# Will this change to a Trainium2 kernel pass its check?

The kernel runs 3 model parts in a row (whispd, granmoe, helium) on the 8 cores of one Trainium2 chip. It is written with Tile and Bass and kept as a source tree under src/, which a build step joins into one file. The check builds it, runs it in the instruction-level simulator with the race detector on, and compares the outputs with a reference. The source before the change passes.

## The change

~~~diff
--- a/src/schedule.py
+++ b/src/schedule.py
@@ -37,31 +37,38 @@
     norms.normalize(k)
     cross_kv.turned(k, 0, index)
     cross_kv.lifted(k, 0)
-    for i in range(cross_kv.OWN):
-        if i + 1 < cross_kv.OWN:
-            cross_kv.turned(k, i + 1, index)
-            cross_kv.lifted(k, i + 1)
-        cross_kv.products(k, i, index)
+    for i in range(4):
+        cross_kv.turned(k, i + 1, index)
+        cross_kv.lifted(k, i + 1)
+        cross_kv.product_keys(k, i, index)
+        cross_kv.product_values(k, i, index)
         cross_kv.copies(k, i)
         if i == 2:
             norms.turn_in(k)
-        if i == 4:
+        if i == 3:
             wait(k, k.pe, ("vec.qkv", 48), ("ln_a.hi", 3))
             qkv.seed(k)
             biases.emit(k, 1)
-        if i in (3, 5):
-            cross_kv.piece(k, i // 4)
+    cross_kv.piece(k, 0)
     qkv.emit(k, index)
     self_attn.scores(k)
+    cross_kv.product_keys(k, 4, index)
     self_attn.maxima(k)
     self_attn.shift(k)
+    cross_kv.product_values(k, 4, index)
     self_attn.mix(k)
+    cross_kv.turned(k, 5, index)
     self_attn.turned(k)
     out_proj.gather(k, "heads", t.mix_t, t.mix_all, ("self.dve", 7))
+    cross_kv.lifted(k, 5)
+    cross_kv.copies(k, 4)
+    cross_kv.product_keys(k, 5, index)
+    cross_kv.product_values(k, 5, index)
+    cross_kv.copies(k, 5)
+    cross_kv.piece(k, 1)
     out_proj.seed_x(k, index)
     norms.other_gains(k)
     cross_q.seed(k)
-    warm.spin(k, 14)
     out_proj.project(k, "heads", index, "wo", 2, t.mix_all)
     norms.before_cross(k)
     cross_q.emit(k, index)
--- a/src/whispd/cross_kv.py
+++ b/src/whispd/cross_kv.py
@@ -17,16 +17,19 @@
     t = k.t
     wait(k, k.act, ("kv.turned", i + 1), ("kv.pv", max(i - 1, 0)))
     k.act.copy(out=t.mem_t[:, i % 2], in_=k.pb[7][:, 0:768].rearrange("p (c r) -> p c r", c=6)).then_inc(k.sem("kv.mem_t"), 1)
-def products(k, i, index):
+def product_keys(k, i, index):
     t, ps, mem_t = k.t, k.ps[5 + i % 2], k.t.mem_t[:, i % 2]
     if i == 0:
         need(k, k.pe, index, "wck.0")
-        need(k, k.pe, index, "wcv.0")
         wait(k, k.pe, ("bias.dve", 3))
     wait(k, k.pe, ("kv.keys", max(2 * i - 2, 0)), ("kv.mem_t", i + 1))
     for n, (out, cols) in enumerate(pair_and_third(ps, 128)):
         last = chain(k.pe, out, [(t.wck[:, c, cols], mem_t[:, c, :]) for c in range(6)], opens=n == 0)
     last.then_inc(k.sem("kv.pk"), 1)
+def product_values(k, i, index):
+    t, mem_t = k.t, k.t.mem_t[:, i % 2]
+    if i == 0:
+        need(k, k.pe, index, "wcv.0")
     wait(k, k.pe, ("kv.vals", max(i - 1, 0)))
     chain(k.pe, k.ps[i % 2][:, 0:192], [(mem_t[:, c, :], t.wcv[:, c, :]) for c in range(6)], opens=True).then_inc(k.sem("kv.pv"), 1)
 def copies(k, i):
--- a/src/whispd/out_proj.py
+++ b/src/whispd/out_proj.py
@@ -7,7 +7,7 @@
 HALVES = ((0, 0, 512), (1, 512, 768))
 def seed_x(k, index):
     need(k, k.pe, index, "x")
-    wait(k, k.pe, ("vec.cross", 64))
+    wait(k, k.pe, ("vec.cross", 64), ("kv.vals", 6))
     x = k.t.x[:].rearrange("q p d -> q (p d)")
     for bank, lo, hi in HALVES:
         out = k.ps[bank][0:ROWS, 0 : hi - lo]
~~~

## Review

The change splits the cross key and value products, moves most of rounds 4 and 5 among and past the self-attention steps and drops a warm.spin. Which steps does src/schedule.py place before and after this region, and which modules does it call there?

~~~text
$ cat -n src/schedule.py | sed -n '1,80p'
1	from src.common import consts, exchange, stream, tables, vectors, warm
2	from src.common.order import wait
3	from src.granmoe import combine, experts
4	from src.granmoe import loads as granmoe_loads
5	from src.granmoe import tokens as granmoe_tokens
6	from src.helium import attend, cache, output
7	from src.helium import loads as helium_loads
8	from src.helium import qkv as helium_qkv
9	from src.helium import tokens as helium_tokens
10	from src.whispd import biases, cross_attn, cross_kv, cross_q, handover, loads, mlp, norms, out_proj, qkv, self_attn
11	def emit(k):
12	    early, late = granmoe_loads.weights(k)
13	    every = loads.weights(k) + early + helium_loads.cached_keys(k) + late + helium_loads.weights(k)
14	    index = {load.name: i for i, load in enumerate(every)}
15	    enter(k, every)
16	    whispd(k, index)
17	    granmoe(k, index)
18	    helium(k, index)
19	    settle(k)
20	def enter(k, every):
21	    vectors.fetch(k, k.sp, "kv", loads.group(k, "kv"))
22	    stream.issue(k, every)
23	    tables.logs(k)
24	    k.locate()
25	    consts.emit(k)
26	    exchange.meet(k)
27	    for name in ("gain", "qkv", "cross", "mlp"):
28	        vectors.fetch(k, k.pool, name, loads.group(k, name))
29	    vectors.fetch(k, k.pool, "granmoe", granmoe_loads.vectors(k))
30	    vectors.fetch(k, k.pool, "helium", helium_loads.vectors(k))
31	def whispd(k, index):
32	    t = k.t
33	    k.pe.wait_ge(k.sem("consts.pool"), 1)
34	    wait(k, k.pe, ("vec.kv", 32), ("consts.dve", 2))
35	    norms.statistics(k, index)
36	    biases.emit(k, 0)
37	    norms.normalize(k)
38	    cross_kv.turned(k, 0, index)
39	    cross_kv.lifted(k, 0)
40	    for i in range(cross_kv.OWN):
41	        if i + 1 < cross_kv.OWN:
42	            cross_kv.turned(k, i + 1, index)
43	            cross_kv.lifted(k, i + 1)
44	        cross_kv.products(k, i, index)
45	        cross_kv.copies(k, i)
46	        if i == 2:
47	            norms.turn_in(k)
48	        if i == 4:
49	            wait(k, k.pe, ("vec.qkv", 48), ("ln_a.hi", 3))
50	            qkv.seed(k)
51	            biases.emit(k, 1)
52	        if i in (3, 5):
53	            cross_kv.piece(k, i // 4)
54	    qkv.emit(k, index)
55	    self_attn.scores(k)
56	    self_attn.maxima(k)
57	    self_attn.shift(k)
58	    self_attn.mix(k)
59	    self_attn.turned(k)
60	    out_proj.gather(k, "heads", t.mix_t, t.mix_all, ("self.dve", 7))
61	    out_proj.seed_x(k, index)
62	    norms.other_gains(k)
63	    cross_q.seed(k)
64	    warm.spin(k, 14)
65	    out_proj.project(k, "heads", index, "wo", 2, t.mix_all)
66	    norms.before_cross(k)
67	    cross_q.emit(k, index)
68	    out_proj.seed_bias(k)
69	    cross_attn.emit(k)
70	    cross_attn.finish(k)
71	    out_proj.gather(k, "heads2", t.mix_t2, t.mix_all2, ("cross.mix_t", 1))
72	    mlp.seed(k)
73	    warm.spin(k, 18, bank=3)
74	    consts.emit_folds(k)
75	    out_proj.project(k, "heads2", index, "wco", 6, t.mix_all2)
76	    norms.before_mlp(k)
77	    tables.gelu(k)
78	    mlp.up(k, index)
79	    mlp.quarter(k)
80	    tables.logs(k)
~~~

Lines 31 to 80 place qkv, self_attn, out_proj, norms and cross_q around the moved rounds; the helper modules are imported on lines 1 to 10. Which engines, banks and semaphores do the steps of src/whispd/cross_kv.py use?

~~~text
$ cat -n src/whispd/cross_kv.py | sed -n '1,80p'
1	from src.common import exchange
2	from src.common.matmul import chain
3	from src.common.order import wait
4	from src.common.stream import need
5	from src.common.transpose import turn
6	from src.whispd import biases
7	from src.whispd.config import E, HEADS
8	from src.whispd.qkv import pair_and_third
9	OWN = 6
10	PIECES = ((0, 4), (4, 6))
11	def turned(k, i, index):
12	    t = k.t
13	    need(k, k.pe, index, f"mem.{(0, 1, 1, 3, 3, 3)[i]}")
14	    wait(k, k.pe, ("kv.mem_t", i))
15	    turn(k.pe, [(k.pb[7][:, c * 128 : c * 128 + 128], t.mem[:, i, c:768:6]) for c in range(6)], t.ident).then_inc(k.sem("kv.turned"), 1)
16	def lifted(k, i):
17	    t = k.t
18	    wait(k, k.act, ("kv.turned", i + 1), ("kv.pv", max(i - 1, 0)))
19	    k.act.copy(out=t.mem_t[:, i % 2], in_=k.pb[7][:, 0:768].rearrange("p (c r) -> p c r", c=6)).then_inc(k.sem("kv.mem_t"), 1)
20	def products(k, i, index):
21	    t, ps, mem_t = k.t, k.ps[5 + i % 2], k.t.mem_t[:, i % 2]
22	    if i == 0:
23	        need(k, k.pe, index, "wck.0")
24	        need(k, k.pe, index, "wcv.0")
25	        wait(k, k.pe, ("bias.dve", 3))
26	    wait(k, k.pe, ("kv.keys", max(2 * i - 2, 0)), ("kv.mem_t", i + 1))
27	    for n, (out, cols) in enumerate(pair_and_third(ps, 128)):
28	        last = chain(k.pe, out, [(t.wck[:, c, cols], mem_t[:, c, :]) for c in range(6)], opens=n == 0)
29	    last.then_inc(k.sem("kv.pk"), 1)
30	    wait(k, k.pe, ("kv.vals", max(i - 1, 0)))
31	    chain(k.pe, k.ps[i % 2][:, 0:192], [(mem_t[:, c, :], t.wcv[:, c, :]) for c in range(6)], opens=True).then_inc(k.sem("kv.pv"), 1)
32	def copies(k, i):
33	    t = k.t
34	    wait(k, k.dve, ("kv.pk", i + 1))
35	    biases.keys_out(k, t.keys_c[0:E, i], k.ps[5 + i % 2], 0, 128, k.sem("kv.keys"))
36	    wait(k, k.act, ("kv.pv", i + 1))
37	    by_head = k.ps[i % 2][:, 0:192].rearrange("r (h e) -> r h e", h=HEADS)
38	    k.act.copy(out=t.values_c[:, i, :, 0:E], in_=by_head).then_inc(k.sem("kv.vals"), 1)
39	def piece(k, n):
40	    t, (lo, hi) = k.t, PIECES[n]
41	    wait(k, k.pool, ("kv.keys", 2 * hi), ("kv.vals", hi))
42	    flat = lambda ap: ap.rearrange("p i h e -> p (i h e)")
43	    exchange.across_halves(k, f"kv.in{n}", [
44	        (flat(t.keys_c[0:E, OWN + lo : OWN + hi]), flat(t.keys_c[0:E, lo:hi])),
45	        (flat(t.values_c[:, OWN + lo : OWN + hi]), flat(t.values_c[:, lo:hi])),
46	    ])
~~~

The earlier lines put five self_attn steps directly among the moved rounds. Which engines, PSUM banks and semaphores does src/whispd/self_attn.py use, and do its matmuls touch the banks of cross_kv?

~~~text
$ cat -n src/whispd/self_attn.py | sed -n '1,80p'
1	from src.common import softmax
2	from src.common.kinds import ds
3	from src.common.matmul import chain
4	from src.common.order import wait
5	from src.common.transpose import turn
6	from src.whispd.config import E, HEADS, ROWS, SCALE, WIDE
7	SHIFTED = (4, 2)
8	def scores(k):
9	    t, ps, pe = k.t, k.ps, k.pe
10	    ident = t.ident[0:ROWS, 0:ROWS]
11	    wait(k, pe, ("consts.pool", 5), ("qkv.act", 2), ("qkv.dve", 2))
12	    for bank, heads in ((4, (0, 1)), (2, (2,))):
13	        n = len(heads)
14	        wide = t.mask[:, ds(k.at.pe_mask, 192)].rearrange("q (o r) -> q o r", o=1).broadcast_to([ROWS, n, 192])
15	        chain(pe, ps[bank][0:ROWS, 0 : n * 192].rearrange("q (h r) -> q h r", h=n), [(ident, wide)], opens=True)
16	        for i, h in enumerate(heads):
17	            last = chain(pe, ps[bank][0:ROWS, i * 192 : i * 192 + 192], [(t.queries[0:E, h, :], t.keys[0:E, h, :])])
18	        last.then_inc(k.sem("self.pe"), 1)
19	def maxima(k):
20	    t, ps, pe = k.t, k.ps, k.pe
21	    done, dve = k.sem("self.pe"), k.sem("self.dve")
22	    k.dve.wait_ge(done, 1)
23	    softmax.negated_max(k.dve, t.neg[:, 0:2], ps[4][0:ROWS, 0:384].rearrange("q (h r) -> q h r", h=2)).then_inc(dve, 1)
24	    k.dve.wait_ge(done, 2)
25	    softmax.negated_max(k.dve, t.neg[:, 2:3], ps[2][0:ROWS, 0:192]).then_inc(dve, 1)
26	    wait(k, pe, ("qkv.act", 3), ("self.dve", 2))
27	    for h in range(HEADS):
28	        last = softmax.max_row(pe, ps[3][E : E + 1, h * 96 : h * 96 + 96], t.neg[:, h : h + 1], t.ident)
29	    last.then_inc(done, 1)
30	    k.act.wait_ge(done, 3)
31	    k.act.copy(out=t.queries[E : E + 1], in_=ps[3][E : E + 1, 0:288].rearrange("e (h q) -> e h q", h=3)).then_inc(k.sem("self.act"), 1)
32	def shift(k):
33	    t, ps, pe = k.t, k.ps, k.pe
34	    done = k.sem("self.pe")
35	    strip = t.mask_t[:].rearrange("r j q -> r (j q)")
36	    for j, bank in enumerate(SHIFTED):
37	        hidden = strip[:, ds(k.at.pe_mask + 96 * j, 96)].rearrange("r (o q) -> r o q", o=1).broadcast_to([ROWS, HEADS, 96])
38	        chain(pe, ps[bank][0:ROWS, 0:288].rearrange("r (h q) -> r h q", h=3), [(t.ident[0:ROWS, 0:ROWS], hidden)], opens=True)
39	    wait(k, pe, ("self.act", 1))
40	    for j, bank in enumerate(SHIFTED):
41	        for h in range(HEADS):
42	            last = chain(pe, ps[bank][0:ROWS, h * 96 : h * 96 + 96], [(t.keys[:, h, j * 96 : j * 96 + 96], t.queries[:, h, :])])
43	        last.then_inc(done, 1)
44	        k.act.wait_ge(done, 4 + j)
45	        softmax.weights(k.act, t.probs[:, j, :], ps[bank][0:ROWS, 0:288], SCALE).then_inc(k.sem("self.act"), 1)
46	def mix(k):
47	    t, ps, pe = k.t, k.ps, k.pe
48	    done = k.sem("self.pe")
49	    wait(k, pe, ("consts.dve", 3))
50	    for j in range(2):
51	        wait(k, pe, ("self.act", 2 + j))
52	        for h in range(HEADS):
53	            last = chain(pe, ps[3][0:ROWS, h * WIDE : h * WIDE + WIDE], [(t.probs[:, j, h * 96 : h * 96 + 96], t.values[:, j, h, :])], opens=j == 0 and h == 0)
54	    last.then_inc(done, 1)
55	    k.dve.wait_ge(done, 6)
56	    mixed = ps[3][0:ROWS, 0 : HEADS * WIDE].rearrange("q (h e) -> q h e", h=HEADS)
57	    softmax.divide(k.dve, t.mixed[:].rearrange("q (h e) -> q h e", h=HEADS), mixed, t.inverse[:], k.sem("self.dve"), 2, t.v_bias[0:ROWS, 1, :])
58	def turned(k):
59	    t, done = k.t, k.sem("self.pe")
60	    wait(k, k.pe, ("self.dve", 6))
61	    turn(k.pe, [(k.pb[4][0:32, j * 96 : j * 96 + 96], t.mixed[:, j:192:6]) for j in range(6)], t.ident).then_inc(done, 1)
62	    k.dve.wait_ge(done, 7)
63	    k.dve.tensor_copy(out=t.mix_t[:], in_=k.pb[4][0:32, 0:576]).then_inc(k.sem("self.dve"), 1)
~~~

The schedule calls qkv.seed at round 3 instead of 4 and qkv.emit ahead of the products of rounds 4 and 5. Which banks and waits does src/whispd/qkv.py use?

~~~text
$ cat -n src/whispd/qkv.py | sed -n '1,80p'
1	from src.common.kinds import ds
2	from src.common.matmul import chain, row
3	from src.common.order import wait
4	from src.common.stream import need
5	from src.whispd import biases
6	from src.whispd.config import B_Q, E, ROWS
7	def pair_and_third(bank, n):
8	    return ((bank[:, 0:n], slice(0, 2 * E)), (bank[0:E, n : 2 * n], slice(2 * E, 3 * E)))
9	def seed(k):
10	    wait(k, k.pe, ("vec.qkv", 48), ("consts.dve", 2))
11	    for i, (out, cols) in enumerate(pair_and_third(k.ps[4], 192)):
12	        row(k.pe, out, k.t.rows[0:1, B_Q + cols.start : B_Q + cols.stop], k.t.ones[0:1, 0:192], opens=i == 0)
13	def emit(k, index):
14	    t, ps, pe = k.t, k.ps, k.pe
15	    done = k.sem("qkv.pe")
16	    wait(k, pe, ("ln_a.lo", 3), ("ln_a.hi", 3))
17	    for bank, name in ((4, "wq"), (2, "wk")):
18	        need(k, pe, index, name + ".0")
19	        for i, (out, cols) in enumerate(pair_and_third(ps[bank], 192)):
20	            last = chain(pe, out, [(getattr(t, name)[:, c, cols], t.h_t[:, c, :]) for c in range(6)], opens=bank == 2 and i == 0)
21	        last.then_inc(done, 1)
22	    need(k, pe, index, "wv.0")
23	    wait(k, pe, ("bias.dve", 6))
24	    for j in range(2):
25	        last = chain(pe, ps[3][0:ROWS, j * 192 : j * 192 + 192], [(t.h_t[:, c, j * 96 : j * 96 + 96], t.wv[:, c, :]) for c in range(6)], opens=j == 0)
26	    last.then_inc(done, 1)
27	    copies(k)
28	def copies(k):
29	    t, ps, act, dve = k.t, k.ps, k.sem("qkv.act"), k.sem("qkv.dve")
30	    k.act.wait_ge(k.sem("qkv.pe"), 1)
31	    mine = ds(k.at.act_rows, 96)
32	    both = ps[4][0:E, 0:384].rearrange("e (h q) -> e h q", h=2)
33	    k.act.copy(out=t.queries[0:E, 0:3:2, :], in_=both[:, :, mine]).then_inc(act, 1)
34	    k.act.copy(out=t.queries[0:E, 1, :], in_=ps[4][E : 2 * E, mine]).then_inc(act, 1)
35	    wait(k, k.dve, ("qkv.pe", 2), ("bias.dve", 6))
36	    biases.keys_out(k, t.keys[0:E], ps[2], 1, 192, dve)
37	    k.act.wait_ge(k.sem("qkv.pe"), 3)
38	    k.act.copy(out=t.values[:, :, :, 0:E], in_=ps[3][0:ROWS, 0:384].rearrange("r (j h e) -> r j h e", j=2, h=3)).then_inc(act, 1)
~~~

The change adds a wait on kv.vals 6 to seed_x in src/whispd/out_proj.py. Which banks do seed_x, gather and project use, and which waits stand on each engine there?

~~~text
$ cat -n src/whispd/out_proj.py | sed -n '1,80p'
1	from src.common import exchange
2	from src.common.kinds import ds
3	from src.common.matmul import chain, row
4	from src.common.order import wait
5	from src.common.stream import need
6	from src.whispd.config import B_CO, B_O, ROWS
7	HALVES = ((0, 0, 512), (1, 512, 768))
8	def seed_x(k, index):
9	    need(k, k.pe, index, "x")
10	    wait(k, k.pe, ("vec.cross", 64))
11	    x = k.t.x[:].rearrange("q p d -> q (p d)")
12	    for bank, lo, hi in HALVES:
13	        out = k.ps[bank][0:ROWS, 0 : hi - lo]
14	        chain(k.pe, out, [(k.t.ident[0:ROWS, 0:ROWS], x[:, ds(k.at.pe_half + lo, hi - lo)])], opens=True)
15	        row(k.pe, out, k.t.ones[0:1, 0:96], k.t.rows[0:1, B_O + lo : B_O + hi])
16	def seed_bias(k):
17	    wait(k, k.pe, ("vec.mlp", 80), ("ln_c.dve", 5), ("ln_c.act", 3))
18	    for bank, lo, hi in HALVES:
19	        row(k.pe, k.ps[bank][0:ROWS, 0 : hi - lo], k.t.ones[0:1, 0:96], k.t.rows[0:1, B_CO + lo : B_CO + hi])
20	def gather(k, name, src, out, after):
21	    wait(k, k.pool, after)
22	    exchange.within_half(k, name, lambda g, member: (out[32 * g : 32 * g + 32].rearrange("p j q -> p (j q)"), src[:]))
23	def project(k, name, index, weights, pieces, mixed):
24	    w = getattr(k.t, weights)
25	    for i in range(max(pieces - 3, 0), pieces):
26	        need(k, k.pe, index, f"{weights}.{i}")
27	    exchange.landed(k, k.pe, name, 32)
28	    for bank, lo, hi in HALVES:
29	        chain(k.pe, k.ps[bank][0:ROWS, 0 : hi - lo], [(mixed[:, j, :], w[:, j, lo:hi]) for j in range(6)]).then_inc(k.sem(name + ".pe"), 1)
30	def residual(k, name):
31	    return [(k.ps[bank][0:ROWS, 0 : hi - lo], lo, [(name + ".pe", bank + 1)]) for bank, lo, hi in HALVES]
~~~

Hazards so far: banks 0, 1, 5, 6, 7 and slots of mem_t, the order of exchanges on Pool, early biases.emit, and weight memory reused before rounds 4 and 5. Which loads wait on which kv or qkv counts in src/whispd/loads.py?

~~~text
$ cat -n src/whispd/loads.py | sed -n '1,80p'
1	from src.common.stream import Load
2	from src.common.vectors import as_row, by_partition
3	from src.whispd import config as c
4	GAINS = {"g_a": c.GAIN_A, "b_a": c.BIAS_A, "g_c": c.GAIN_C, "b_c": c.BIAS_C, "g_m": c.GAIN_M, "b_m": c.BIAS_M}
5	ROWS = {"b_q": c.B_Q, "b_k": c.B_K, "b_v": c.B_V, "b_o": c.B_O, "b_ck": c.B_CK, "b_cv": c.B_CV, "b_cq": c.B_CQ, "b_co": c.B_CO, "b_up": c.B_UP, "b_down": c.B_DOWN}
6	def vector(k, name):
7	    src = k.ins["whispd_" + name]
8	    if name in GAINS:
9	        return k.t.gains_in[:, GAINS[name] : GAINS[name] + 6], by_partition(src[:], 6)
10	    return k.t.rows[0:1, ROWS[name] : ROWS[name] + src.shape[0]], as_row(src[:])
11	GROUPS = {
12	    "gain": ("g_a", "b_a"),
13	    "kv": ("b_ck", "b_cv"),
14	    "qkv": ("b_q", "b_k", "b_v"),
15	    "cross": ("b_o", "g_c", "b_c", "b_cq"),
16	    "mlp": ("b_co", "g_m", "b_m", "b_up", "b_down"),
17	}
18	def group(k, name):
19	    return [vector(k, v) for v in GROUPS[name]]
20	def _rows(k, dst, name, pieces=1, after=(), trickle=False):
21	    w, src, n = getattr(k.t, dst), k.ins["whispd_" + name].rearrange("(p c) n -> p c n", c=6), 6 // pieces
22	    return [Load(f"{dst}.{i}", w[:, n * i : n * i + n, :], src[:, n * i : n * i + n, :], after if i == 0 else (), trickle) for i in range(pieces)]
23	def weights(k):
24	    mem = k.ins["whispd_mem"].rearrange("(p i) d -> p i d", p=128)
25	    down = k.ins["whispd_w_down"].rearrange("(m p) n -> p m n", p=128)
26	    mem = [Load(f"mem.{a}", k.t.mem[:, a:b, :], mem[:, a:b, :]) for a, b in ((0, 1), (1, 3), (3, 6))]
27	    heads = (("heads", 32), ("heads.left", 32))
28	    return [
29	        Load("x", k.t.x[:], k.ins["whispd_x"].rearrange("(p r) d -> r p d", p=2)),
30	        mem[0],
31	        *_rows(k, "wck", "w_ck"),
32	        *_rows(k, "wcv", "w_cv"),
33	        *mem[1:],
34	        *_rows(k, "wq", "w_q"),
35	        *_rows(k, "wk", "w_k"),
36	        *_rows(k, "wv", "w_v"),
37	        *_rows(k, "wo", "w_o", 2),
38	        *_rows(k, "wcq", "w_cq"),
39	        *_rows(k, "wco", "w_co", 6, trickle=True),
40	        *_rows(k, "wup", "w_up", 6, trickle=True),
41	        *[Load(f"wdown.{i}", k.t.wdown[:, 3 * i : 3 * i + 3, :], down[:, 3 * i : 3 * i + 3, :], heads if i == 0 else ()) for i in range(2)],
42	    ]
~~~

The product_keys step of round 0 waits on bias.dve 3 and copies calls biases.keys_out, while biases.emit 1 moves to round 3. Which bank does biases.emit write, and how many increments does keys_out make?

~~~text
$ cat -n src/whispd/biases.py | sed -n '1,60p'
1	from src.common.kinds import ADD
2	from src.common.matmul import row
3	from src.common.order import wait
4	from src.whispd.config import B_CK, B_CV, B_K, B_V, E
5	def emit(k, n):
6	    t, bank, ones = k.t, k.ps[(5, 3)[n]], k.t.ones
7	    first_k, first_v = ((B_CK, B_CV), (B_K, B_V))[n]
8	    for h in range(3):
9	        at = E if h == 1 else 0
10	        row(k.pe, bank[at : at + E, 192 + h : 193 + h], t.rows[0:1, first_k + h * E : first_k + h * E + E], ones[0:1, 0:1], opens=h < 2)
11	    row(k.pe, bank[:, 0:192], ones[0:1, 0:128], t.rows[0:1, first_v : first_v + 192], opens=True).then_inc(k.sem("bias.pe"), 1)
12	    wait(k, k.dve, ("bias.pe", n + 1))
13	    k.dve.tensor_copy(out=t.k_bias[0:E, n, 0:3:2], in_=bank[0:E, 192:195:2]).then_inc(k.sem("bias.dve"), 1)
14	    k.dve.tensor_copy(out=t.k_bias[E : 2 * E, n, 1:2], in_=bank[E : 2 * E, 193:194]).then_inc(k.sem("bias.dve"), 1)
15	    k.dve.tensor_copy(out=t.v_bias[:, n, :], in_=bank[:, 0:192]).then_inc(k.sem("bias.dve"), 1)
16	def keys_out(k, out, bank, n, width, sem):
17	    t, dve = k.t, k.dve
18	    both = bank[0:E, 0 : 2 * width].rearrange("e (h r) -> e h r", h=2)
19	    wide = t.k_bias[0:E, n, 0:3:2].rearrange("e (h o) -> e h o", o=1).broadcast_to([E, 2, width])
20	    dve.tensor_tensor(out=out[:, 0:3:2, :], in0=both, in1=wide, op=ADD).then_inc(sem, 1)
21	    dve.tensor_scalar(out=out[:, 1, :], in0=bank[E : 2 * E, 0:width], scalar1=t.k_bias[E : 2 * E, n, 1:2], scalar2=None, op0=ADD).then_inc(sem, 1)
~~~

Line 41 of src/whispd/loads.py lets the wdown load start at heads 32 and heads.left 32, which may precede the late rounds. Where are wdown, wck, wcv, mem and mem_t placed, and what overlaps?

~~~text
$ grep -rnE 'wdown|wck|wcv|mem_t|\bmem\b|keys_c|values_c' src
src/common/consts.py:16:    dve.memset(t.values_c[:, 0:6, :, 64], 1.0).then_inc(d, 1)
src/common/consts.py:22:    for step, out in enumerate((t.keys[64:65], t.keys_c[64:65]), 3):
src/whispd/cross_attn.py:21:    chain(k.pe, bank[0:ROWS, :].rearrange("q (i r) -> q i r", i=4), [(t.queries_c[0:E, h, :], t.keys_c[0:E, 4 * j : 4 * j + 4, h, :])], opens=True).then_inc(k.sem("cross.s"), 1)
src/whispd/cross_attn.py:38:    wait(k, k.pe, ("cross.exp", u - 1) if u >= 2 else ("kv.mem_t", 6))
src/whispd/cross_attn.py:41:        last = k.pe.matmul(bank[:, i * 96 : i * 96 + 96], lhsT=t.keys_c[:, 4 * j + i, h, :], rhs=t.queries_c[:, h, :], start=i == 0, stop=True, skip_group_check=True)
src/whispd/cross_attn.py:51:        last = chain(k.pe, k.ps[6][0:ROWS, h * WIDE : h * WIDE + WIDE], [(t.probs_c[:, h, i, :], t.values_c[:, i, h, :])], opens=h == 0 and i == 0)
src/whispd/cross_kv.py:13:    need(k, k.pe, index, f"mem.{(0, 1, 1, 3, 3, 3)[i]}")
src/whispd/cross_kv.py:14:    wait(k, k.pe, ("kv.mem_t", i))
src/whispd/cross_kv.py:15:    turn(k.pe, [(k.pb[7][:, c * 128 : c * 128 + 128], t.mem[:, i, c:768:6]) for c in range(6)], t.ident).then_inc(k.sem("kv.turned"), 1)
src/whispd/cross_kv.py:19:    k.act.copy(out=t.mem_t[:, i % 2], in_=k.pb[7][:, 0:768].rearrange("p (c r) -> p c r", c=6)).then_inc(k.sem("kv.mem_t"), 1)
src/whispd/cross_kv.py:21:    t, ps, mem_t = k.t, k.ps[5 + i % 2], k.t.mem_t[:, i % 2]
src/whispd/cross_kv.py:23:        need(k, k.pe, index, "wck.0")
src/whispd/cross_kv.py:24:        need(k, k.pe, index, "wcv.0")
src/whispd/cross_kv.py:26:    wait(k, k.pe, ("kv.keys", max(2 * i - 2, 0)), ("kv.mem_t", i + 1))
src/whispd/cross_kv.py:28:        last = chain(k.pe, out, [(t.wck[:, c, cols], mem_t[:, c, :]) for c in range(6)], opens=n == 0)
src/whispd/cross_kv.py:31:    chain(k.pe, k.ps[i % 2][:, 0:192], [(mem_t[:, c, :], t.wcv[:, c, :]) for c in range(6)], opens=True).then_inc(k.sem("kv.pv"), 1)
src/whispd/cross_kv.py:35:    biases.keys_out(k, t.keys_c[0:E, i], k.ps[5 + i % 2], 0, 128, k.sem("kv.keys"))
src/whispd/cross_kv.py:38:    k.act.copy(out=t.values_c[:, i, :, 0:E], in_=by_head).then_inc(k.sem("kv.vals"), 1)
src/whispd/cross_kv.py:44:        (flat(t.keys_c[0:E, OWN + lo : OWN + hi]), flat(t.keys_c[0:E, lo:hi])),
src/whispd/cross_kv.py:45:        (flat(t.values_c[:, OWN + lo : OWN + hi]), flat(t.values_c[:, lo:hi])),
src/whispd/mlp.py:39:        need(k, k.pe, index, f"wdown.{i}")
src/whispd/mlp.py:43:            last = chain(k.pe, k.ps[6 + bank][0:ROWS, 0 : hi - lo], [(t.hid_t[:, m, :], t.wdown[:, m, lo:hi])])
src/whispd/plan.py:8:    ("mem", [128, 6, 768], BF16),
src/whispd/plan.py:9:    ("wck", [128, 6, 192], BF16),
src/whispd/plan.py:10:    ("wcv", [128, 6, 192], BF16),
src/whispd/plan.py:15:    ("wdown", [128, 6, 768], BF16),
src/whispd/plan.py:43:    ("keys_c", [65, 12, 3, 128], BF16),
src/whispd/plan.py:44:    ("values_c", [128, 12, 3, 65], BF16),
src/whispd/plan.py:45:    ("mem_t", [128, 2, 6, 128], BF16),
src/whispd/plan.py:54:OVER_KEYS, _ = lay("state", AT["keys_c"], [
src/whispd/plan.py:58:OWN, OVER_END = lay("state", AT["keys_c"] + 7680, [("own", [24, 768], BF16)])
src/whispd/plan.py:60:assert OVER_END <= AT["values_c"]
src/whispd/plan.py:61:OVER_MEM, _ = lay("state", AT["mem_t"] + 1536, [("y0_rest", [64, 768], BF16)])
src/whispd/loads.py:24:    mem = k.ins["whispd_mem"].rearrange("(p i) d -> p i d", p=128)
src/whispd/loads.py:26:    mem = [Load(f"mem.{a}", k.t.mem[:, a:b, :], mem[:, a:b, :]) for a, b in ((0, 1), (1, 3), (3, 6))]
src/whispd/loads.py:30:        mem[0],
src/whispd/loads.py:31:        *_rows(k, "wck", "w_ck"),
src/whispd/loads.py:32:        *_rows(k, "wcv", "w_cv"),
src/whispd/loads.py:33:        *mem[1:],
src/whispd/loads.py:41:        *[Load(f"wdown.{i}", k.t.wdown[:, 3 * i : 3 * i + 3, :], down[:, 3 * i : 3 * i + 3, :], heads if i == 0 else ()) for i in range(2)],
(46 lines in all)
~~~

The grep showed the placement in src/whispd/plan.py, wdown on line 15 and overlays on lines 54 to 61. Which bytes of the stream region does wdown share with mem, wck and wcv?

~~~text
$ cat -n src/whispd/plan.py | sed -n '1,80p'
1	from src.common import plan as shared
2	from src.common.arena import lay
3	from src.common.kinds import BF16, F32
4	STREAM, _ = lay("stream", 0, [
5	    ("wq", [128, 6, 192], BF16),
6	    ("wk", [128, 6, 192], BF16),
7	    ("wv", [128, 6, 192], BF16),
8	    ("mem", [128, 6, 768], BF16),
9	    ("wck", [128, 6, 192], BF16),
10	    ("wcv", [128, 6, 192], BF16),
11	    ("wo", [128, 6, 768], BF16),
12	    ("wcq", [128, 6, 192], BF16),
13	    ("wco", [128, 6, 768], BF16),
14	    ("wup", [128, 6, 768], BF16),
15	    ("wdown", [128, 6, 768], BF16),
16	])
17	CONSTS, CONSTS_END = lay("consts", shared.END, [
18	    ("rows", [1, 4224], BF16),
19	    ("gains_in", [128, 36], BF16),
20	    ("gains", [128, 36], F32),
21	    ("k_bias", [128, 2, 3], F32),
22	    ("v_bias", [128, 2, 192], BF16),
23	])
24	STATE, STATE_END = lay("state", 0, [
25	    ("x", [96, 2, 768], BF16),
26	    ("xn", [96, 2, 768], BF16),
27	    ("h_t", [128, 6, 192], BF16),
28	    ("ln_stats", [96, 2, 2, 6], F32),
29	    ("ln_mean", [96, 2, 2], F32),
30	    ("ln_rstd", [96, 2], F32),
31	    ("ln_shift", [96, 1], F32),
32	    ("neg", [96, 3], BF16),
33	    ("neg9", [96, 9], F32),
34	    ("inverse", [96, 3], F32),
35	    ("queries", [65, 3, 96], BF16),
36	    ("keys", [65, 3, 192], BF16),
37	    ("values", [96, 2, 3, 65], BF16),
38	    ("probs", [96, 2, 288], BF16),
39	    ("mixed", [96, 192], BF16),
40	    ("mix_t", [32, 576], BF16),
41	    ("mix_all", [128, 6, 96], BF16),
42	    ("queries_c", [65, 3, 96], BF16),
43	    ("keys_c", [65, 12, 3, 128], BF16),
44	    ("values_c", [128, 12, 3, 65], BF16),
45	    ("mem_t", [128, 2, 6, 128], BF16),
46	    ("mix_t2", [32, 576], BF16),
47	    ("mix_all2", [128, 6, 96], BF16),
48	    ("slices", [96, 768], BF16),
49	    ("y0", [128, 768], BF16),
50	])
51	AT = {name: at for name, _, _, _, at in STATE}
52	OVER_X, _ = lay("state", AT["x"], [("probs_c", [128, 3, 12, 96], BF16)])
53	OVER_PROBS, _ = lay("state", AT["x"], [("quarter_x", [96, 768], F32)])
54	OVER_KEYS, _ = lay("state", AT["keys_c"], [
55	    ("hid_t", [128, 6, 96], BF16),
56	    ("part", [96, 768], BF16),
57	])
58	OWN, OVER_END = lay("state", AT["keys_c"] + 7680, [("own", [24, 768], BF16)])
59	AT |= {name: at for name, _, _, _, at in OVER_KEYS}
60	assert OVER_END <= AT["values_c"]
61	OVER_MEM, _ = lay("state", AT["mem_t"] + 1536, [("y0_rest", [64, 768], BF16)])
62	PLACES = STREAM + CONSTS + STATE + OWN + OVER_MEM + OVER_X + OVER_PROBS + OVER_KEYS
~~~

src/whispd/plan.py lays its stream tensors end to end, so wdown shares no bytes with mem, wck or wcv. The loads list of src/schedule.py line 13 joins whispd loads with granmoe and helium ones. Which counts do the helium loads wait on in src/helium/loads.py?

~~~text
$ cat -n src/helium/loads.py | sed -n '1,30p'
1	from src.common.stream import Load
2	READ_OUT = (("heads.pe", 2), ("cq.pe", 1))
3	READ_OUT2 = (("heads2.pe", 2),)
4	def vectors(k):
5	    t = k.t
6	    rows = [(t.hel_gain_in[:].rearrange("p (h c) -> p h c", h=2), k.ins["helium_g_a"].rearrange("(h p c) -> p h c", h=2, c=8))]
7	    for out, name in ((t.cos_in, "cos"), (t.sin_in, "sin")):
8	        src = k.ins["helium_" + name].rearrange("o i -> i o")
9	        rows += [(out[odd:128:2, :], src) for odd in (0, 1)]
10	    return rows
11	def cached_keys(k):
12	    src = k.ins["helium_k_past"].rearrange("b o s e -> s (b o) e")
13	    return [Load(f"k_cache.{n}", k.t.k_cache[:, 8 * n : 8 * n + 8, :], src[:, 8 * n : 8 * n + 8, :], READ_OUT, True) for n in range(3)]
14	def weights(k):
15	    t, out = k.t, []
16	    for name in ("q", "k", "v"):
17	        src = k.ins["helium_w_" + name].rearrange("(h p c) n -> p h c n", h=2, c=8)
18	        dst = getattr(t, f"w{name}_h")[:].rearrange("p (h c) n -> p h c n", h=2)
19	        out.append(Load(f"w{name}_h", dst, src, READ_OUT))
20	    after = (*READ_OUT2, ("x2", 16))
21	    out.append(Load("v_cache", t.v_cache[:], k.ins["helium_v_past"].rearrange("b o s e -> s (b o) e"), after))
22	    out.append(Load("woh", t.woh[:], k.ins["helium_w_o"].rearrange("(p j) n -> p j n", j=16), READ_OUT))
23	    return out
~~~

READ_OUT rests on heads.pe 2 and cq.pe 1; heads.pe is raised by PE after seed_x. Earlier lines show cross_attn.py waiting on kv.mem_t 6 and reading keys_c. Which waits stand before its accesses to the banks, keys_c and values_c?

~~~text
$ cat -n src/whispd/cross_attn.py | sed -n '1,80p'
1	from concourse import mybir
2	from src.common import exchange, softmax
3	from src.common.kinds import FREE
4	from src.common.matmul import chain
5	from src.common.order import wait
6	from src.common.transpose import turn
7	from src.whispd.config import E, HEADS, ROWS, SCALE, TILES, WIDE
8	ROUNDS = 3
9	RING = 2
10	SHIFTED = (5, 7)
11	def scores(k, r):
12	    t, (h, j) = k.t, divmod(r, ROUNDS)
13	    bank = k.ps[2 + r % RING]
14	    if r == 0:
15	        wait(k, k.pe, ("cq.act", 2))
16	    if r in (1, 2):
17	        exchange.landed(k, k.pe, f"kv.in{r - 1}", 16)
18	    if r >= RING:
19	        before, step = divmod(r - RING, ROUNDS)
20	        wait(k, k.pe, ("cross.max", 4 * before + step + 1))
21	    chain(k.pe, bank[0:ROWS, :].rearrange("q (i r) -> q i r", i=4), [(t.queries_c[0:E, h, :], t.keys_c[0:E, 4 * j : 4 * j + 4, h, :])], opens=True).then_inc(k.sem("cross.s"), 1)
22	    k.dve.wait_ge(k.sem("cross.s"), r + 1)
23	    softmax.negated_max(k.dve, t.neg9[:, r : r + 1], bank[0:ROWS, :]).then_inc(k.sem("cross.max"), 1)
24	    if j == ROUNDS - 1:
25	        k.dve.wait_ge(k.sem("cross.max"), 4 * h + 3)
26	        k.dve.tensor_reduce(out=t.neg[:, h : h + 1], in_=t.neg9[:, 3 * h : 3 * h + 3], axis=FREE, op=mybir.AluOpType.min).then_inc(k.sem("cross.max"), 1)
27	def max_row(k, h):
28	    t = k.t
29	    wait(k, k.pe, ("cross.max", 4 * h + 4), ("cross.row", h))
30	    src = k.ps[4][E : E + 1, h * 96 : h * 96 + 96]
31	    softmax.max_row(k.pe, src, t.neg[:, h : h + 1], t.ident).then_inc(k.sem("cross.r"), 1)
32	def row_copy(k, h):
33	    k.act.wait_ge(k.sem("cross.r"), h + 1)
34	    k.act.copy(out=k.t.queries_c[E : E + 1, h, :], in_=k.ps[4][E : E + 1, h * 96 : h * 96 + 96]).then_inc(k.sem("cross.row"), 1)
35	def shifted(k, h, j):
36	    t, u = k.t, ROUNDS * h + j
37	    bank = k.ps[SHIFTED[u % 2]]
38	    wait(k, k.pe, ("cross.exp", u - 1) if u >= 2 else ("kv.mem_t", 6))
39	    wait(k, k.pe, ("cross.row", h + 1))
40	    for i in range(4):
41	        last = k.pe.matmul(bank[:, i * 96 : i * 96 + 96], lhsT=t.keys_c[:, 4 * j + i, h, :], rhs=t.queries_c[:, h, :], start=i == 0, stop=True, skip_group_check=True)
42	    last.then_inc(k.sem("cross.st"), 1)
43	    k.act.wait_ge(k.sem("cross.st"), u + 1)
44	    out = t.probs_c[:, h, 4 * j : 4 * j + 4, :]
45	    softmax.weights(k.act, out, bank[:, 0:384].rearrange("r (i q) -> r i q", i=4), SCALE).then_inc(k.sem("cross.exp"), 1)
46	def mix(k, h):
47	    t = k.t
48	    for i in range(TILES):
49	        if i % 4 == 0:
50	            wait(k, k.pe, ("cross.exp", ROUNDS * h + i // 4 + 1))
51	        last = chain(k.pe, k.ps[6][0:ROWS, h * WIDE : h * WIDE + WIDE], [(t.probs_c[:, h, i, :], t.values_c[:, i, h, :])], opens=h == 0 and i == 0)
52	    if h == HEADS - 1:
53	        last.then_inc(k.sem("cross.pv"), 1)
54	def emit(k):
55	    wait(k, k.pe, ("kv.keys", 12), ("kv.vals", 6))
56	    scores(k, 0)
57	    scores(k, 1)
58	    scores(k, 2)
59	    scores(k, 3)
60	    max_row(k, 0)
61	    row_copy(k, 0)
62	    scores(k, 4)
63	    shifted(k, 0, 0)
64	    scores(k, 5)
65	    shifted(k, 0, 1)
66	    shifted(k, 0, 2)
67	    scores(k, 6)
68	    max_row(k, 1)
69	    row_copy(k, 1)
70	    scores(k, 7)
71	    shifted(k, 1, 0)
72	    scores(k, 8)
73	    mix(k, 0)
74	    shifted(k, 1, 1)
75	    shifted(k, 1, 2)
76	    max_row(k, 2)
77	    row_copy(k, 2)
78	    mix(k, 1)
79	    shifted(k, 2, 0)
80	    shifted(k, 2, 1)
~~~

cross_attn waits keys 12, vals 6 and mem_t 6. The overlays on lines 54 to 61 of src/whispd/plan.py lie over keys_c and mem_t, and the grep named src/whispd/mlp.py. Which waits stand before the writes over keys_c in that file?

~~~text
$ cat -n src/whispd/mlp.py | sed -n '1,80p'
1	from src.common import exchange
2	from src.common.kinds import ADD, FN
3	from src.common.matmul import chain, row
4	from src.common.order import wait
5	from src.common.prenorm import ORDER, ready
6	from src.common.stream import need
7	from src.whispd.config import B_DOWN, B_UP, ROWS
8	from src.whispd.out_proj import HALVES
9	def seed(k):
10	    t = k.t
11	    for m in range(6):
12	        row(k.pe, _hidden(k, m), t.rows[0:1, B_UP + 128 * m : B_UP + 128 * m + 128], t.ones[0:1, 0:96], opens=m % 3 == 0)
13	    for bank, lo, hi in HALVES:
14	        row(k.pe, k.ps[6 + bank][0:ROWS, 0 : hi - lo], t.quarter[0:1, 0:96], t.rows[0:1, B_DOWN + lo : B_DOWN + hi], opens=True)
15	def _hidden(k, m):
16	    return k.ps[4 + m // 3][:, m % 3 * 96 : m % 3 * 96 + 96]
17	def up(k, index):
18	    t = k.t
19	    for i in (3, 4, 5):
20	        need(k, k.pe, index, f"wup.{i}")
21	    for m in range(6):
22	        for c in ORDER:
23	            if m == 0:
24	                ready(k, k.pe, "ln_m", c)
25	            last = chain(k.pe, _hidden(k, m), [(t.wup[:, c, 128 * m : 128 * m + 128], t.h_t[:, c, 0:96])])
26	        if m % 3 == 2:
27	            last.then_inc(k.sem("mlp.up"), 1)
28	    exchange.left(k, k.act, ("kv.in0", 16), ("kv.in1", 16))
29	    for i in range(2):
30	        wait(k, k.act, ("mlp.up", i + 1))
31	        k.act.activation(out=t.hid_t[:, 3 * i : 3 * i + 3, :], in_=k.ps[4 + i][:, 0:288].rearrange("f (m q) -> f m q", m=3), func=FN.Gelu_apprx_tanh).then_inc(k.sem("mlp.act"), 1)
32	def quarter(k):
33	    wait(k, k.act, ("ln_m.dve", 5), ("ln_m.act", 3))
34	    for bank, lo, hi in HALVES:
35	        k.act.mul(k.t.quarter_x[:, lo:hi], k.ps[bank][0:ROWS, 0 : hi - lo], 0.25).then_inc(k.sem("mlp.quarter"), 1)
36	def down(k, index):
37	    t = k.t
38	    for i in range(2):
39	        need(k, k.pe, index, f"wdown.{i}")
40	    for bank, lo, hi in HALVES:
41	        for m in range(6):
42	            wait(k, k.pe, ("mlp.act", m // 3 + 1))
43	            last = chain(k.pe, k.ps[6 + bank][0:ROWS, 0 : hi - lo], [(t.hid_t[:, m, :], t.wdown[:, m, lo:hi])])
44	        last.then_inc(k.sem("mlp.down"), 1)
45	    for bank, lo, hi in HALVES:
46	        wait(k, k.dve, ("mlp.down", bank + 1), ("mlp.quarter", bank + 1))
47	        k.dve.tensor_tensor(out=t.part[:, lo:hi], in0=k.ps[6 + bank][0:ROWS, 0 : hi - lo], in1=t.quarter_x[:, lo:hi], op=ADD).then_inc(k.sem("mlp.part"), 1)
~~~

Not read, among others: softmax.py, the body of warm.spin, norms.py, cross_q.py, and exchange.py, stream.py and arena.py in src/common.

## Verdict

1. The change moves most of rounds 4 and 5 of cross_kv among and after the self_attn steps (turned 4 and lifted 4 stay in the loop), splits keys from values, brings qkv.seed and biases.emit 1 to round 3, sends kv.in1 after heads and drops a spin.
2. Banks 0 and 1: seed_x formerly followed the kv.vals copies through ACT order and qkv.act. Now its own wait on kv.vals 6 covers both banks. This risk weighs most and is closed.
3. mem_t and bank 7: lifted 5 waits kv.pv 4, after both readers of slot 1 in round 3; turned 5 waits kv.mem_t 5.
4. Banks 5 and 6: product_keys 4 and 5 wait kv.keys 6 and 8. cross_attn waits kv.keys 12, kv.vals 6, kv.mem_t 6.
5. Banks 3 and 4: biases.emit 1 follows ln_a.hi 3; qkv.emit waits bias.dve 6. The self_attn steps use banks 2, 3, 4.
6. Deadlock: each moved wait is met by an increment emitted earlier in the new order, so in-order engines advance.
7. Weights: wdown, gated by heads, shares no bytes with mem, wck, wcv. The helium loads with READ_OUT wait on heads.pe 2, raised on PE after round 5.
8. Pool: separate semaphores for heads and kv.in1; mlp.up waits both kv.in left counts before hid_t.
9. Unread, thus open: softmax.py, norms.py, cross_q.py, exchange.py, stream.py and arena.py, among others, and the body of spin, of which the change drops one call.

Forecast: passes.

## The check

~~~text
tile_stack_whispd_granmoe_helium.py: 45 modules, 1498 lines
Relative error of output 0 in the simulator: 4.685e-03
Relative error of output 1 in the simulator: 5.065e-03
Relative error of output 2 in the simulator: 6.042e-03
1 passed
~~~

## What the pass rests on

The check passed, as predicted, with relative errors of 4.685e-03, 5.065e-03 and 6.042e-03, which alone does not show why. The late copies of rounds 4 and 5 read banks 0 and 1 just before seed_x opens them on PE. Is the kv.vals 6 wait in seed_x what keeps these accesses in order?

The wait on kv.vals 6 in seed_x holds PE until ACT has copied the value products of rounds 4 and 5 out of banks 0 and 1, which seed_x then overwrites. The PE waits after product_values 4, among them self.act 3, self.dve 6, kv.mem_t 6, kv.keys 8 and kv.vals 4, cover neither of those two copies: kv.mem_t 6 comes from lifted 5, ahead of them on ACT. Without the wait, PE writes both banks with no order against the ACT reads, so the race detector should stop the run.

~~~diff
--- a/src/whispd/out_proj.py
+++ b/src/whispd/out_proj.py
@@ -7,7 +7,7 @@
 HALVES = ((0, 0, 512), (1, 512, 768))
 def seed_x(k, index):
     need(k, k.pe, index, "x")
-    wait(k, k.pe, ("vec.cross", 64), ("kv.vals", 6))
+    wait(k, k.pe, ("vec.cross", 64))
     x = k.t.x[:].rearrange("q p d -> q (p d)")
     for bank, lo, hi in HALVES:
         out = k.ps[bank][0:ROWS, 0 : hi - lo]
~~~

A data race: the race detector likely raises RaceCondition on PSUM bank 0 or 1, between the PE matmul of seed_x in src/whispd/out_proj.py and the ACT copy on line 41 or so of src/whispd/cross_kv.py.

~~~text
tile_stack_whispd_granmoe_helium.py: 45 modules, 1498 lines
E   concourse.bass_interp.WorkerRaceCondition: Worker process crashed during simulation: 1 (exit code 1), 2 (exit code 1), 3 (exit code 1), 4 (exit code 1), 5 (exit code 1), 6 (exit code 1), 7 (exit code 1), 8 (exit code 1)
E   Worker 1 raised bass_rust.PsumBankConflict: PSUM bank conflict (core 0): PE WRITE(banks) and the earlier Activation READ(banks) both use PSUM bank 0, partitions 0-31, and nothing orders them: the earlier instruction is Activation instruction #24 and engine PE is only synchronized with Activation instructions through #23. Two engines may not access one 2048-byte PSUM bank within the same 32-partition quadrant at the same time, reads included and whether or not their bytes overlap (here partitions 0-127 on Activation and 0-95 on PE): the bank is one single-ported RAM per partition and the hardware does not arbitrate. On trn2 the NEFF runs to completion and NRT reports TRAINIUM_NC_ERROR_TYPE_PSUM_COLLISION (NRT_EXEC_COMPLETED_WITH_ERR, code 1004), a colliding read can return corrupted data and a colliding Activation or DVE write is mostly dropped; measured for every pairing of a PE write, an Activation read or write and a DVE read or write in one block, clean across quadrants and across banks. Order the two with a semaphore wait, or put them on different banks. (neuron-cc's schedule
E   Prior Instruction I-4911 : ACT TensorCopy wait:S[kv.pv]>=5 out=[dt.bfloat16@timed_kernel/values_c_139_set+780:[[2340, 128], [65, 3], [1, 64]]] in=[dt.float32@banks_set:[[4096, 128], [1, 192]]]  update:S[kv.vals]++1 layer=timed_kernel
E   Current Instruction I-6480 :  PE Matmult out=[dt.float32@banks_set:[[4096, 96], [1, 512]]] in=[dt.bfloat16@timed_kernel/x_120_set:R[PE_tmp_26530][[1536, 96], [1, 512]], dt.bfloat16@timed_kernel/ident_94_set:[[128, 96], [1, 96]]] start_tensor_calc=True stop_tensor_calc=True tile_size=(128, 128) tile_position=(0, 0)  layer=timed_kernel
E   Prior READ AP: PhysicalAccessPattern(ap=[[4096, 128], [1, 192]], offset=0, dtype=dt.float32, dynamic_ap_info=None, memref='banks', memsetref='banks_set', shape_register=None, bass_ap=None)
E   Current WRITE AP: PhysicalAccessPattern(ap=[[4096, 96], [1, 512]], offset=0, dtype=dt.float32, dynamic_ap_info=None, memref='banks', memsetref='banks_set', shape_register=None, bass_ap=None)
E   Prior Instruction Traceback:
E     File "test_sim_stack_whispd_granmoe_helium.py", line 1161, in test_tile_stack_whispd_granmoe_helium
E       _rtest()
E     File "test_sim_stack_whispd_granmoe_helium.py", line 867, in test_tile_stack_whispd_granmoe_helium
E       _ret = tile_stack_whispd_granmoe_helium_kernel(tc, ins, outs)
E     File "src/main.py:19, in tile_stack_whispd_granmoe_helium_kernel
E       schedule__emit(k)
E     File "src/schedule.py:16, in schedule__emit
E       schedule__whispd(k, index)
E     File "src/schedule.py:64, in schedule__whispd
E       whispd_cross_kv__copies(k, 4)
E     File "src/whispd/cross_kv.py:41, in whispd_cross_kv__copies
E       k.act.copy(out=t.values_c[:, i, :, 0:whispd_config__E], in_=by_head).then_inc(k.sem("kv.vals"), 1)
E   Current Instruction Traceback:
E     File "test_sim_stack_whispd_granmoe_helium.py", line 1161, in test_tile_stack_whispd_granmoe_helium
E       _rtest()
E     File "test_sim_stack_whispd_granmoe_helium.py", line 867, in test_tile_stack_whispd_granmoe_helium
E       _ret = tile_stack_whispd_granmoe_helium_kernel(tc, ins, outs)
E     File "src/main.py:19, in tile_stack_whispd_granmoe_helium_kernel
E       schedule__emit(k)
E     File "src/schedule.py:16, in schedule__emit
E       schedule__whispd(k, index)
E     File "src/schedule.py:69, in schedule__whispd
E       whispd_out_proj__seed_x(k, index)
E     File "src/whispd/out_proj.py:14, in whispd_out_proj__seed_x
E       common_matmul__chain(k.pe, out, [(k.t.ident[0:whispd_config__ROWS, 0:whispd_config__ROWS], x[:, common_kinds__ds(k.at.pe_half + lo, hi - lo)])], opens=True)
E     File "src/common/matmul.py:4, in common_matmul__chain
E       last = pe.matmul(out, lhsT=lhs_t, rhs=rhs, start=opens and i == 0, stop=i == len(pairs) - 1, skip_group_check=True)
E   (The other workers' errors are in this exception's `raised`, and on stderr.)
1 failed
~~~

## Why

In src/schedule.py the change places the ACT copies of rounds 4 and 5 of src/whispd/cross_kv.py, which read banks 0 and 1, shortly before seed_x in src/whispd/out_proj.py opens those banks on PE. The added PE wait on kv.vals 6 orders both copies before these writes. With that wait removed, worker 1 reported a conflict on bank 0 between the seed_x matmul and the copy of round 4: PE was synchronized with ACT through #23, and the copy was #24. The runs do not isolate the bank 1 copy or the other waits of the moved rounds. In these versions, the seed_x writes held where PE had first waited past the last value copies out of banks 0 and 1, through qkv.act or kv.vals 6, and failed where its waits stopped before the copy of round 4.

Read before the verdict: src/schedule.py:1-80, src/whispd/cross_kv.py:1-80, src/whispd/self_attn.py:1-80, src/whispd/qkv.py:1-80, src/whispd/out_proj.py:1-80, src/whispd/loads.py:1-80, src/whispd/biases.py:1-60, src/whispd/plan.py:1-80, src/helium/loads.py:1-30, src/whispd/cross_attn.py:1-80, src/whispd/mlp.py:1-80.
